# Will this change to a Trainium2 kernel pass its check?

The kernel runs 3 model parts in a row (switch, bloom560, glmedge) on the 8 cores of one Trainium2 chip. It is written with Tile and Bass and kept as a source tree under src/, which a build step joins into one file. The check builds it, runs it in the instruction-level simulator with the race detector on, and compares the outputs with a reference. The source before the change passes.

## The change

~~~diff
--- a/src/bloom560/attention.py
+++ b/src/bloom560/attention.py
@@ -32,18 +32,15 @@
     def sent(self, g, turned):
         out = self.k.a.mix2[64 * (g % 2) : 64 * (g % 2) + 64, :, 64 * (g // 2) : 64 * (g // 2) + 64]
         return out.rearrange("p s (b j) -> p b s j", b=2), turned.rearrange("p (b s j) -> p b s j", b=2, s=8)
-def attention(k, loads, biases):
+def attention(k, biases):
     k.dve.wait(k.nc.scalar, biases)
     k.dve.wait(k.nc.vector, biases)
     one, two = Projection(k, 0, (0, 1, 5, 7)), Projection(k, 1, (3, 1, 1, 3))
     one.project(K)
     one.project(Q)
     one.project(V)
-    def keys():
-        two.project(K, one.ticks[K])
-        k.pe.wait(k.nc.sync, k.pe.n)
-        loads()
     Attention(k, (one, two)).run({
-        1: one.turn, 3: keys, 4: lambda: two.project(Q), 5: lambda: two.project(V, two.ticks[K]), 6: lambda: two.turn(two.ticks[Q]),
+        1: one.turn, 3: lambda: two.project(K, one.ticks[K]), 4: lambda: two.project(Q),
+        5: lambda: two.project(V, two.ticks[K]), 6: lambda: two.turn(two.ticks[Q]),
     })
 
--- a/src/bloom560/outproj.py
+++ b/src/bloom560/outproj.py
@@ -17,7 +17,8 @@
     for lo, hi in HALVES:
         for r in range(8):
             last = nc.tensor.matmul(a.ps[:, lo:hi], a.got2[:, r, :], a.wo2[:, r, lo:hi], start=False, stop=r == 7, skip_group_check=True)
-        ticks.append(k.pe(last))
+            if r == 7 or not ticks:
+                ticks.append(k.pe(last))
     return ticks
 def norm(k, ticks):
     nc, a, pe, v, s, dve, act = k.nc, k.a, k.pe, k.nc.vector, k.nc.scalar, k.dve, k.act
--- a/src/bloom560/sections.py
+++ b/src/bloom560/sections.py
@@ -2,7 +2,7 @@
 from src.common.kernel import ACTF
 from src.common.norm import LN_EXP
 from src.common.order import finished, section
-from src.common.warm import touch, warm
+from src.common.warm import after, touch, warm
 from src.glmedge import front as glm_front
 from src.glmedge import load as glm_load
 from src.glmedge import mlp as glm_mlp
@@ -25,17 +25,19 @@
         pe="ps ident vrows wraw2 ba2 wext2 bx2 wqkv2 zall2_0 zall2_1 vt2 qa2 qb2 k2 p2 pt2 v2 nat2 zeros",
         act="ps zeros bias2 qa2 vt2 v2 s2 negm2 p2 pt2",
         dve="ps cols bias2 qb2 k2 alibi2 negm2 s2 pt2 rec2 nat2 mix2",
-        pool="strip3",
+        pool="strip3 zall2_1 seen",
     ):
         glm_front.constants(k)
-        def loads():
-            load.load_up(k, (2, 7))
-            load.load_row_biases(k)
-            load.load_down(k, range(4))
         touch(k, pe="wqkv2", act="qa2 vt2 v2 p2", dve="k2 qb2 s2 mix2")
         biases = prepare.biases(k)
         warm(k, 3, 8)
-        attention.attention(k, loads, biases)
+        after(k, k.nc.sync, "zall2_1")
+        load.load_up(k, (5, 6))
+        k.dve.wait(k.nc.sync, biases)
+        load.load_up(k, (2, 7))
+        load.load_row_biases(k)
+        load.load_down(k, range(5))
+        attention.attention(k, biases)
 def feed(k):
     nc = k.nc
     with section(
@@ -45,12 +47,12 @@
         dve="g3 g3f w3u",
     ):
         gain = glm_load.load_gain(k)
-        touch(k, pe="wo2 wu2_0 wu2_1 wu2_3 wu2_4 wu2_5 wu2_6 wd2_0 wd2_1", act="hid2", dve="z3 h3t")
+        touch(k, pe="wo2 wu2_0 wu2_3 wu2_5 wu2_6 wu2_2 wu2_7 wd2_0 wd2_1", act="hid2", dve="z3 h3t")
         outproj.begin(k)
         warm(k, 2, 3)
-        ticks = outproj.project(k)
-        k.pe.wait(nc.sync, ticks[0])
-        late = load.load_down(k, range(4, 8))
+        arrived, *ticks = outproj.project(k)
+        k.pe.wait(nc.sync, arrived)
+        late = load.load_down(k, range(5, 8))
         k.pe.wait(nc.sync, ticks[1])
         loaded = glm_load.load_gate_up(k) | {"g": gain}
         ready = outproj.norm(k, ticks)
--- a/src/common/constants.py
+++ b/src/common/constants.py
@@ -13,6 +13,7 @@
     ("ones", [128], BF),
     ("zeros", [512], BF),
     ("same16", [16], BF),
+    ("seen", [2], BF),
 )
 ALL = "ident flip below blocks ones zeros count pos16 counti"
 def build(k):
--- a/src/common/exchange.py
+++ b/src/common/exchange.py
@@ -31,8 +31,12 @@
     through_hbm = every is None
     every = k.nc.dram_tensor(f"{tile.display_name}_all", [8, 128, n], BF) if through_hbm else every
     rows = out[:, :].rearrange("(b r j) f -> b j r f", b=4, r=8)
-    sync.dma_start(out=rows[:, :, 0, :], in_=tile[:])
+    own = lambda: sync.dma_start(out=rows[:, :, 0, :], in_=tile[:])
+    if through_hbm:
+        own()
     def store(blocks):
+        if 0 in blocks and not through_hbm:
+            own()
         for b in blocks:
             part = every[1:, 32 * b : 32 * b + 32, :].rearrange("r j f -> j r f") if through_hbm else every[32 * b : 32 * b + 32, 1:, :]
             sync.dma_start(out=rows[b, :, 1:, :], in_=part)
--- a/src/common/warm.py
+++ b/src/common/warm.py
@@ -12,4 +12,7 @@
             last = eng.activation(column(name), k.a.zeros[:, 0:1], ACTF.Copy) if eng is nc.scalar else eng.memset(column(name), 0.0)
         if names:
             c.wait(eng, c(last))
+def after(k, engine, name):
+    g = k.nc.gpsimd
+    k.pool.wait(engine, k.pool(g.tensor_copy(k.a.seen[0:1, 0:1], k.a.first_column(name)[0:1, :])))
 
--- a/src/glmedge/mlp.py
+++ b/src/glmedge/mlp.py
@@ -20,7 +20,7 @@
 def turn(k):
     nc, a, act = k.nc, k.a, k.act
     ticks = []
-    for half, bank in enumerate((2, 7)):
+    for half, bank in enumerate((5, 6)):
         out = a.bank(bank, dtype=BF)[:, 0:512]
         for t in range(4):
             last = nc.tensor.transpose(out[:, 128 * t : 128 * t + 128], a.x4n[:, 4 * half + t :: KT], a.ident[:])
@@ -36,7 +36,7 @@
             for m in range(first, first + n):
                 out = a.bank(3 + 2 * i + first // 4)[:, 128 * (m % 4) : 128 * (m % 4) + 128]
                 for t in range(KT):
-                    act.wait(nc.tensor, turned[t // 4])
+                    act.wait(nc.tensor, turned[i or t // 4])
                     last = nc.tensor.matmul(out, w[:, 0, t, 128 * m : 128 * m + 128], a.x4[:, t, :], start=t == 0, stop=t == KT - 1)
             tick = pe(last)
             pe.wait(v if i else s, tick)
@@ -47,10 +47,12 @@
                 act.wait(v, gate)
                 ticks.append(dve(v.tensor_tensor(hid[:, lo:hi], a.gate3[:, lo:hi], a.bank(5 + first // 4)[:, 0 : hi - lo], op=ALU.mult)))
     return ticks
+def residual(k):
+    a = k.a
+    for n in range(4):
+        k.nc.tensor.matmul(a.bank(BANKS[n]), a.own3[0:32, :], a.y1b[0:32, 512 * (n % 2) : 512 * (n % 2) + 512], start=True, stop=False)
 def down(k, hid):
     nc, a, pe = k.nc, k.a, k.pe
-    for n in range(4):
-        last = nc.tensor.matmul(a.bank(BANKS[n]), a.own3[0:32, :], a.y1b[0:32, 512 * (n % 2) : 512 * (n % 2) + 512], start=True, stop=False)
     for n in range(4):
         for m in range(FT):
             k.dve.wait(nc.tensor, hid[m // 4])
--- a/src/glmedge/sections.py
+++ b/src/glmedge/sections.py
@@ -10,7 +10,8 @@
     ):
         k.nc.scalar.preload_act_table_set("silu_and_others")
         touch(k, pe="w3g wd3 own3 y1b", act="x4 gate3 part3")
-        warm(k, 3, 14)
+        mlp.residual(k)
+        warm(k, 3, 8)
         turned = mlp.turn(k)
         k.pe.wait(k.nc.sync, k.pe.n)
         warm(k, 3, 3)
--- a/src/switch/experts.py
+++ b/src/switch/experts.py
@@ -34,7 +34,7 @@
         ticks.append(dve(v.tensor_tensor(a.hid1[:, m, 0:SLOTS], a.relu1[:, m % 2, :], out[:, 256 : 256 + SLOTS], op=ALU.mult)))
         next(aside, None)
     return ticks
-def down(k, hid, zeros):
+def down(k, hid, zeros, got):
     nc, a, pe = k.nc, k.a, k.pe
     k.pool.wait(nc.tensor, zeros)
     done = []
@@ -42,6 +42,8 @@
         first, second = a.bank(low)[:, 0 : hi - lo], a.bank(high)[:, 0 : hi - lo]
         for m in range(FT):
             k.dve.wait(nc.tensor, hid[m])
+            if lo == 0 and m % 4 == 0:
+                nc.tensor.wait_ge(*got[m // 4])
             last = nc.tensor.matmul(first, a.hid1[:, m, 0:128], a.w_e_down[:, m, lo:hi], start=m == 0, stop=m == FT - 1)
         pe.wait(nc.scalar, pe(last))
         done.append((k.act, k.act(nc.scalar.copy(a.eo[:, 0, lo:hi], first))))
--- a/src/switch/load.py
+++ b/src/switch/load.py
@@ -14,11 +14,10 @@
             k.stream.load(wo1, wo1[rows, h::2, :], w[head, :, :, :])
 def load_own_tokens(k):
     k.stream.load(k.a.xo, k.a.xo[:], src(k.ins["switch_x"], k.pid_s * (32 * D), (256 * D, 4), (D, 32), (1, D)))
-def load_expert(k):
-    for name, tile in (("gate", k.a.w_e_gate), ("up", k.a.w_e_up), ("down", k.a.w_e_down)):
-        order = "e (k p) f -> p (e k) f" if name == "down" else "e (p k) f -> p (e k) f"
-        w = k.ins[f"switch_w_{name}"][bass.ds(k.pid_s, 1), :, :].rearrange(order, p=128)
-        n = tile.shape[1] // 3
-        for i in range(3):
-            k.stream.load(tile, tile[:, n * i : n * i + n, :], w[:, n * i : n * i + n, :])
+def load_expert(k, name):
+    tile = getattr(k.a, f"w_e_{name}")
+    order = "e (k p) f -> p (e k) f" if name == "down" else "e (p k) f -> p (e k) f"
+    w = k.ins[f"switch_w_{name}"][bass.ds(k.pid_s, 1), :, :].rearrange(order, p=128)
+    n = tile.shape[1] // 3
+    return [k.stream.load(tile, tile[:, n * i : n * i + n, :], w[:, n * i : n * i + n, :]) for i in range(3)]
 
--- a/src/switch/outproj.py
+++ b/src/switch/outproj.py
@@ -12,7 +12,8 @@
     for lo, hi in WIDE:
         for r in range(8):
             last = nc.tensor.matmul(a.ps[:, lo:hi], a.got1[:, r, :], a.wo1[:, r, lo:hi], start=False, stop=r == 7)
-        ticks.append(k.pe(last))
+            if r == 7 or not ticks:
+                ticks.append(k.pe(last))
     return ticks
 def select(k, ticks):
     nc, a, pe, act, dve = k.nc, k.a, k.pe, k.act, k.dve
--- a/src/switch/sections.py
+++ b/src/switch/sections.py
@@ -31,12 +31,11 @@
         load.load_own_tokens(k)
         route.load_gates(k)
         columns.direct(k, a.gm1, "switch_g_m", 6)
-        load.load_expert(k)
+        load.load_expert(k, "gate")
+        load.load_expert(k, "up")
         bloom_load.load_qkv(k, left_out)
         bloom_load.load_vectors(k)
         columns.load_turned(k)
-        bloom_load.load_out_projection(k)
-        bloom_load.load_up(k, (0,))
         k.pool.wait(nc.tensor, ident)
         ready, last = {}, {}
         for i in range(4):
@@ -90,7 +89,10 @@
         k.dve(k.nc.vector.tensor_copy(a.gm1f[:], a.gm1[:]))
         outproj.begin(k)
         touch(k, pe="wo1", act="sent", dve="h1", bank=6)
-        outproj.select(k, outproj.project(k))
+        arrived, *ticks = outproj.project(k)
+        k.pe.wait(k.nc.sync, arrived)
+        bloom_load.load_up(k, (0, 1))
+        outproj.select(k, ticks)
         finished(k, k.act, "sent")
         finished(k, k.dve, "sent")
         route.turn(k, route.receiver(k))
@@ -109,10 +111,12 @@
         ready = experts.compaction(k)
         warm(k, 5, 3)
         k.pe.wait(nc.sync, k.pe.n)
-        bloom_load.load_up(k, (1, 3, 4, 5, 6))
+        got_down = load.load_expert(k, "down")
+        bloom_load.load_out_projection(k)
+        bloom_load.load_up(k, (3, 4))
         aside = prepare.alongside(k)
         hid = experts.gate_up(k, ready, aside)
         for _ in aside:
             pass
-        experts.expand(k, hid, experts.down(k, hid, tail))
+        experts.expand(k, hid, experts.down(k, hid, tail, got_down))
 
~~~

## Review

Nothing has been printed yet apart from the change. This call asks which files make up the source tree, so that the placement of memory and the section rules can be found.

~~~text
$ wc -l src/*
    1 src/NAME
   48 src/bloom560/attention.py
    4 src/bloom560/config.py
   24 src/bloom560/front.py
   36 src/bloom560/load.py
   35 src/bloom560/mlp.py
   51 src/bloom560/outproj.py
   23 src/bloom560/plan.py
   57 src/bloom560/prepare.py
   34 src/bloom560/qkv.py
   68 src/bloom560/sections.py
  206 src/build.py
   40 src/common/arena.py
   16 src/common/columns.py
   43 src/common/constants.py
   44 src/common/exchange.py
   25 src/common/kernel.py
   16 src/common/norm.py
   32 src/common/order.py
   92 src/common/softmax.py
   21 src/common/stream.py
   14 src/common/warm.py
    3 src/glmedge/config.py
   32 src/glmedge/front.py
   13 src/glmedge/load.py
   69 src/glmedge/mlp.py
   16 src/glmedge/plan.py
   22 src/glmedge/sections.py
   29 src/main.py
   32 src/schedule.py
   31 src/switch/attention.py
   12 src/switch/combine.py
    6 src/switch/config.py
   69 src/switch/experts.py
   48 src/switch/fallback.py
   48 src/switch/front.py
   23 src/switch/load.py
   48 src/switch/outproj.py
   43 src/switch/plan.py
   56 src/switch/qkv.py
   70 src/switch/route.py
  117 src/switch/sections.py
 1717 total
~~~

The listing gave src/common/order.py among the shared files. This call asks what a section's owner lists enforce between engines.

~~~text
$ cat -n src/common/order.py | sed -n '1,32p'
1	from contextlib import contextmanager
2	class Counter:
3	    def __init__(self, tc, name, engine):
4	        self.sem, self.engine, self.n = tc.alloc_semaphore(name), engine, 0
5	        self.seen = {}
6	    def __call__(self, ins, by=1):
7	        ins.then_inc(self.sem, by)
8	        self.n += by
9	        return self.n
10	    def wait(self, engine, tick):
11	        if tick > self.seen.get(engine, 0):
12	            engine.wait_ge(self.sem, tick)
13	            self.seen[engine] = tick
14	    def reset(self):
15	        self.n, self.seen = 0, {}
16	def finished(k, counter, *names):
17	    k.early.setdefault((counter.sem, counter.n), []).extend(getattr(k.a, x)[:] for x in names)
18	@contextmanager
19	def section(k, name, **uses):
20	    counters = dict(pe=k.pe, act=k.act, dve=k.dve, pool=k.pool)
21	    for c in counters.values():
22	        c.reset()
23	    k.stream.reset()
24	    k.early, done = {}, {}
25	    with k.tc.tile_critical(name=name, done=done):
26	        yield
27	        for which, names in uses.items():
28	            c = counters[which]
29	            assert c.n, (name, which)
30	            done.setdefault((c.sem, c.n), []).extend(getattr(k.a, x)[:] for x in names.split())
31	        for key, tensors in (*k.early.items(), *k.stream.done.items()):
32	            done.setdefault(key, []).extend(tensors)
~~~

The listing gave src/bloom560/plan.py as a likely place of tile offsets. This call asks where the bloom560 tiles lie.

~~~text
$ cat -n src/bloom560/plan.py | sed -n '1,23p'
1	from src.common.arena import A0, BF, F32, W0, WD2, WO2, WQ2, WU2, stack
2	PLAN = {
3	    **{f"wd2_{c}": (WD2 + 8192 * c, [4, 1024], BF) for c in range(8)},
4	    **{f"wu2_{c}": (WU2 + 8192 * c, [4096], BF) for c in range(8)},
5	    **stack(WO2, ("wo2", [8, 1024], BF)),
6	    **stack(WQ2, ("wraw2", [3, 6, 128], BF), ("wqkv2", [6, 3, 128], BF), end=A0),
7	    **stack(WU2 + 16_384, ("wext2", [3, 6, 128], BF), end=WU2 + 21_504),
8	    **stack(W0 + 40_960, ("s2", [2, 1024], F32), ("p2", [2, 1024], BF), ("pt2", [2, 1024], BF), end=W0 + 57_344),
9	    **stack(W0 + 57_344, ("alibi2", [2, 1024], F32), end=WU2),
10	    **stack(
11	        A0,
12	        ("y0b", [768], BF), ("z2", [768], BF), ("z2t", [2, 6, 64], BF), ("qa2", [1024], BF), ("qb2", [1024], BF), ("k2", [1024], BF),
13	        ("vt2", [1024], BF), ("v2", [8, 2, 65], BF), ("nat2", [4, 64], BF), end=A0 + 22_016,
14	    ),
15	    **stack(A0 + 22_016, ("zall2_0", [8, 6, 64], BF), ("zall2_1", [8, 6, 64], BF), ("mix2", [8, 128], BF), ("got2", [8, 128], BF)),
16	    **stack(A0 + 22_016, ("hid2", [32, 128], BF), ("h3t", [8, 128], BF), ("z3", [1024], BF)),
17	    **stack(A0 + 38_944, ("y1b", [1024], BF), ("brow2", [2, 1024], BF), end=A0 + 45_088),
18	    **stack(
19	        A0 + 47_136,
20	        ("slope2", [2], BF), ("ga2", [6], BF), ("ba2", [6], BF), ("gx2", [6], BF), ("bx2", [6], BF), ("ga2f", [6], F32), ("gx2f", [6], F32),
21	        ("gm2", [8], BF), ("bm2", [8], BF), ("gm2f", [8], F32), ("bm2f", [8], F32), ("negm2", [16], F32), ("rec2", [8], F32), ("bias2", [4], F32), ("st2", [4, 6], F32), ("mv2", [2], F32), ("shift2", [1], F32), end=A0 + 48_160,
22	    ),
23	}
~~~

The listing gave src/switch/plan.py as a likely place of tile offsets. This call asks where the switch tiles lie.

~~~text
$ cat -n src/switch/plan.py | sed -n '1,43p'
1	from src.common.arena import A0, BF, F32, I32, WD2, WU2, stack
2	from src.switch.config import SLOTS
3	E0 = WD2
4	N0 = WU2 + 37_376
5	PLAN = {
6	    **stack(E0, ("w_e_gate", [6, 1536], BF), ("w_e_up", [6, 1536], BF), ("w_e_down", [12, 768], BF), end=WU2),
7	    **stack(N0, ("w_raw", [3, 6, 192], BF), ("w_qkv", [6, 3, 128], BF), ("wo1", [8, 768], BF), end=WU2 + 65_536),
8	    **stack(WU2 + 28_672, ("xo", [768], BF)),
9	    **stack(WU2 + 30_720, ("bias_a", [1920], BF), ("bias_b", [1408], BF), end=N0),
10	    **stack(A0, ("x1all", [8, 768], BF), ("h1t", [6, 1024], BF)),
11	    **stack(WU2 + 24_576, ("rb1", [1024], F32)),
12	    **stack(A0, ("s1", [2, 1024], F32), ("p1", [2, 1024], BF), ("pt1", [2, 1024], BF), ("nat1", [4, 64], BF)),
13	    **stack(A0 + 24_576, ("qa1", [1024], BF), ("k1", [1024], BF), ("v1", [8, 2, 65], BF), ("qb1", [512], BF), ("mix1", [8, 128], BF), ("got1", [8, 128], BF)),
14	    **stack(
15	        A0 + 35_872,
16	        ("sel", [2, 128], BF), ("comb", [2, 128], BF), ("compact", [2, 256], BF), ("expand", [2, 2, 128], BF),
17	        ("sent_in", [2, 768], BF), ("back_in", [2, 768], BF),
18	    ),
19	    **stack(WU2 + 21_504, ("junk_v", [768], BF), ("junk_s", [768], BF)),
20	    **stack(
21	        A0,
22	        ("h1", [768], BF), ("sent", [2, 768], BF), ("hc", [6, SLOTS], BF), ("hid1", [12, 192], BF), ("eo", [2, 768], BF),
23	        ("back", [2, 768], BF), ("relu1", [2, SLOTS], F32), end=A0 + 22_016,
24	    ),
25	    **stack(
26	        A0 + 48_160,
27	        ("r1", [8], F32), ("r1h", [8], BF), ("r1l", [8], BF), ("negm1", [12], F32), ("rec1", [4], F32), ("rr", [8], F32), ("rhl", [2], BF), end=A0 + 48_640,
28	    ),
29	}
30	FALLBACK = stack(
31	    A0 + 18_912,
32	    ("fh", [768], BF), ("ft", [6, 128], BF), ("facc", [768], F32), ("fw", [2, 6, 128], BF), ("fd", [768], BF), ("frelu", [128], F32),
33	    ("fhid", [128], BF), ("fgate", [1], F32), ("fterm", [2, 768], BF), end=A0 + 35_872,
34	)
35	ROUTE = stack(
36	    WU2 + 61_184,
37	    ("count", [256], F32),
38	    ("pos16", [2, 16], F32),
39	    ("row16", [2], F32),
40	    ("counti", [256], I32),
41	    ("gown", [8], BF), ("gownf", [8], F32), ("gall", [8, 8], BF), ("mown", [8], BF), ("mall", [8, 8], BF), ("mine", [8], BF), ("mexp", [8, 16], BF),
42	    ("rank", [8], F32), ("val", [2, 2], F32), ("nrow", [2], F32), ("nrowb", [2], BF), ("cnt", [64], F32), ("selg", [2, 128], BF), ("ncmax", [12], F32), ("flag", [2], I32), end=WU2 + 65_536,
43	)
~~~

The plans show wext2 inside wu2_2, wo1 crossing wu2_5 to wu2_7, and s2 starting at 40960, exactly the end of wd2_4. The GLM residual is moved ahead of the warm matmuls. This call asks what the GLM banks and products look like for the moved residual.

~~~text
$ cat -n src/glmedge/mlp.py | sed -n '1,69p'
1	from src.common.arena import BF
2	from src.common.kernel import ACTF, ALU
3	from src.glmedge.config import FT, KT
4	BANKS = (0, 1, 2, 7)
5	def fold(k, loaded, name, tiles):
6	    a, v, dve = k.a, k.nc.vector, k.dve
7	    if "g" in loaded:
8	        for ticket in loaded.pop("g"):
9	            v.wait_ge(*ticket)
10	        dve.wait(v, dve(v.tensor_copy(a.g3f[:], a.g3[:])))
11	    for ticket in loaded.pop(name, ()):
12	        v.wait_ge(*ticket)
13	    w = a.w3g if name == "gate" else a.w3u
14	    for t in tiles:
15	        last = v.tensor_scalar_mul(w[:, 0, t, :], w[:, 0, t, :], a.g3f[:, 0, t : t + 1])
16	    dve.wait(v, dve(last))
17	    for t in tiles:
18	        last = v.scalar_tensor_tensor(w[:, 0, t, :], w[:, 1, t, :], a.g3f[:, 1, t : t + 1], w[:, 0, t, :], op0=ALU.mult, op1=ALU.add)
19	    dve(last)
20	def turn(k):
21	    nc, a, act = k.nc, k.a, k.act
22	    ticks = []
23	    for half, bank in enumerate((2, 7)):
24	        out = a.bank(bank, dtype=BF)[:, 0:512]
25	        for t in range(4):
26	            last = nc.tensor.transpose(out[:, 128 * t : 128 * t + 128], a.x4n[:, 4 * half + t :: KT], a.ident[:])
27	        k.pe.wait(nc.scalar, k.pe(last))
28	        ticks.append(act(nc.scalar.copy(a.x4[:, 4 * half : 4 * half + 4, :], out.rearrange("p (k r) -> p k r", k=4))))
29	    return ticks
30	def gate_up(k, turned):
31	    nc, a, pe, v, s, dve, act = k.nc, k.a, k.pe, k.nc.vector, k.nc.scalar, k.dve, k.act
32	    hid = a.hid3[:].rearrange("p m t -> p (m t)")
33	    ticks = []
34	    for i, w in enumerate((a.w3g, a.w3u)):
35	        for first, n in ((0, 4), (4, 2)):
36	            for m in range(first, first + n):
37	                out = a.bank(3 + 2 * i + first // 4)[:, 128 * (m % 4) : 128 * (m % 4) + 128]
38	                for t in range(KT):
39	                    act.wait(nc.tensor, turned[t // 4])
40	                    last = nc.tensor.matmul(out, w[:, 0, t, 128 * m : 128 * m + 128], a.x4[:, t, :], start=t == 0, stop=t == KT - 1)
41	            tick = pe(last)
42	            pe.wait(v if i else s, tick)
43	            lo, hi = 128 * first, 128 * (first + n)
44	            if i == 0:
45	                gate = act(s.activation(a.gate3[:, lo:hi], a.bank(3 + first // 4)[:, 0 : hi - lo], ACTF.Silu))
46	            else:
47	                act.wait(v, gate)
48	                ticks.append(dve(v.tensor_tensor(hid[:, lo:hi], a.gate3[:, lo:hi], a.bank(5 + first // 4)[:, 0 : hi - lo], op=ALU.mult)))
49	    return ticks
50	def down(k, hid):
51	    nc, a, pe = k.nc, k.a, k.pe
52	    for n in range(4):
53	        last = nc.tensor.matmul(a.bank(BANKS[n]), a.own3[0:32, :], a.y1b[0:32, 512 * (n % 2) : 512 * (n % 2) + 512], start=True, stop=False)
54	    for n in range(4):
55	        for m in range(FT):
56	            k.dve.wait(nc.tensor, hid[m // 4])
57	            last = nc.tensor.matmul(a.bank(BANKS[n]), a.hid3[:, m, :], a.wd3[:, m, 512 * n : 512 * n + 512], start=False, stop=m == FT - 1)
58	        eng, c, copy = (nc.vector, k.dve, nc.vector.tensor_copy) if n % 2 else (nc.scalar, k.act, nc.scalar.copy)
59	        pe.wait(eng, pe(last))
60	        c(copy(a.part3[:, 512 * n : 512 * n + 512], a.bank(BANKS[n])))
61	def add_up(k):
62	    nc, a, pe = k.nc, k.a, k.pe
63	    for n in range(4):
64	        cols, out = slice(512 * n, 512 * n + 512), a.bank(BANKS[n])[0:16, :]
65	        tick = pe(nc.tensor.matmul(out, a.same16[:], a.parts3[:, cols], start=True, stop=True))
66	        eng, c, copy = (nc.vector, k.dve, nc.vector.tensor_copy) if n % 2 else (nc.scalar, k.act, nc.scalar.copy)
67	        pe.wait(eng, tick)
68	        c(copy(a.y2b[0:16, cols], out))
69	    return tick
~~~

The GLM residual keeps banks 0, 1, 2 and 7, turn moves to 5 and 6, and up writes 5 and 6 after turned[1]. The new attend waits on biases and then loads wu2_2 and wu2_7. This call asks which engine reads wext2 and when relative to the biases tick.

~~~text
$ cat -n src/bloom560/prepare.py | sed -n '1,57p'
1	from src.bloom560.config import BIG, KIN
2	from src.common import columns
3	from src.common.arena import BF
4	from src.common.kernel import ACTF, ALU
5	def zero(k):
6	    a, g = k.a, k.nc.gpsimd
7	    for tile in (a.gx2, a.bx2):
8	        g.memset(tile[:], 0.0)
9	    return k.pool(g.memset(a.wext2[:, :, 4:6, :], 0.0))
10	def pad(k):
11	    a, v = k.a, k.nc.vector
12	    v.memset(a.qa2[64:128, :], 0.0)
13	    v.memset(a.qb2[0:64, :], 0.0)
14	    k.dve(v.memset(a.v2[:, :, :, 64:65], 1.0))
15	def alongside(k):
16	    a, g, v, s, pool, dve, act = k.a, k.nc.gpsimd, k.nc.vector, k.nc.scalar, k.pool, k.dve, k.act
17	    ints = a.alibi2[:, 1, :].bitcast(a.counti.dtype)
18	    pool.wait(v, pool(g.iota(ints, pattern=[[1, 1024]], base=-896, channel_multiplier=-1)))
19	    dve.wait(v, dve(v.tensor_scalar_mul(a.alibi2[:, 0, :], ints, a.slope2[:, 0:1])))
20	    yield
21	    scaled = dve(v.tensor_scalar_mul(a.alibi2[:, 1, :], ints, a.slope2[:, 1:2]))
22	    yield
23	    dve.wait(g, scaled)
24	    for h in range(2):
25	        out = a.alibi2[:, h, :]
26	        last = g.affine_select(out=out, in_=out, pattern=[[-1, 1024]], compare_op=ALU.is_ge, fill=-BIG, base=896, channel_multiplier=1)
27	    pool(last)
28	    for f, b in ((a.ga2f, a.ga2), (a.gx2f, a.gx2), (a.gm2f, a.gm2)):
29	        v.tensor_copy(f[:], b[:])
30	    cast = dve(v.tensor_copy(a.bm2f[:], a.bm2[:]))
31	    dve.wait(s, cast)
32	    dve.wait(v, cast)
33	    scaled = None
34	    for t in range(KIN + 1):
35	        if scaled is not None:
36	            act.wait(v, scaled)
37	            out = a.wqkv2[0:43, t - 1, :, :]
38	            dve(v.scalar_tensor_tensor(out, a.wext2[0:43, :, t - 1, :], a.gx2f[0:43, t - 1 : t], out, op0=ALU.mult, op1=ALU.add))
39	        if t < KIN:
40	            scaled = act(s.activation(a.wqkv2[:, t, :, :], a.wraw2[:, :, t, :], ACTF.Copy, scale=a.ga2f[:, t : t + 1]))
41	        yield
42	def biases(k):
43	    nc, a, v, pe, dve = k.nc, k.a, k.nc.vector, k.pe, k.dve
44	    pe.wait(v, pe(columns.turn(k, a.bank(7))))
45	    cols = dve(v.tensor_copy(a.cols[:], a.bank(7).bitcast(BF)[:, 0 : columns.NT]))
46	    dve.wait(nc.tensor, cols)
47	    for m in range(3):
48	        out = a.bank(7)[:, m : m + 1]
49	        for t in range(KIN):
50	            nc.tensor.matmul(out, a.wraw2[:, m, t, :], a.ba2[:, t : t + 1], start=t == 0, stop=False)
51	        for t in range(KIN):
52	            last = nc.tensor.matmul(out, a.wext2[0:43, m, t, :], a.bx2[0:43, t : t + 1], start=False, stop=t == KIN - 1)
53	    pe.wait(v, pe(last))
54	    dve.wait(v, cols)
55	    at = columns.AT["bloom560_b_q"]
56	    dve.wait(v, dve(v.tensor_tensor(a.bias2[:, 0:3], a.bank(7)[:, 0:3], a.cols[:, at : at + 3], op=ALU.add)))
57	    return dve(v.tensor_scalar(a.bias2[:, 3:4], a.bias2[:, 0:1], 0.125, None, op0=ALU.mult))
~~~

attend now loads wd2_4 itself, so late holds chunks 5 to 7. This call asks how mlp.down picks its tickets and whether chunk 4 would be missing.

~~~text
$ cat -n src/bloom560/mlp.py | sed -n '1,35p'
1	from src.bloom560.config import FT, KT
2	from src.bloom560.outproj import HALVES, row_bias
3	from src.common.columns import turned
4	from src.common.kernel import ACTF
5	def up(k, ready):
6	    nc, a, pe, act, s = k.nc, k.a, k.pe, k.act, k.nc.scalar
7	    ticks = []
8	    for g in range(FT // 4):
9	        bank = a.bank(3 + g % 4)
10	        if g >= 4:
11	            act.wait(nc.tensor, ticks[g - 4])
12	        for m in range(4 * g, 4 * g + 4):
13	            for t in range(KT):
14	                if g == 0:
15	                    ready[t][0].wait(nc.tensor, ready[t][1])
16	                w = getattr(a, f"wu2_{t}")
17	                last = nc.tensor.matmul(bank[:, 128 * (m % 4) : 128 * (m % 4) + 128], w[:, 128 * m : 128 * m + 128], a.h3t[:, t, :], start=t == 0, stop=t == KT - 1)
18	        pe.wait(s, pe(last))
19	        for m in range(4 * g, 4 * g + 4):
20	            last = s.activation(a.hid2[:, m, :], bank[:, 128 * (m % 4) : 128 * (m % 4) + 128], ACTF.Gelu_apprx_tanh, bias=turned(a, "bloom560_b_up", m))
21	        ticks.append(act(last))
22	    return ticks
23	def down(k, ticks, late):
24	    nc, a = k.nc, k.a
25	    done = []
26	    for lo, hi in HALVES:
27	        row_bias(k, 1, lo)
28	        for m in range(FT):
29	            k.act.wait(nc.tensor, ticks[m // 4])
30	            if lo == 0 and m % 4 == 0 and m // 4 in late:
31	                nc.tensor.wait_ge(*late[m // 4])
32	            w = getattr(a, f"wd2_{m // 4}")
33	            last = nc.tensor.matmul(a.ps[:, lo:hi], a.hid2[:, m, :], w[:, m % 4, lo:hi], start=False, stop=m == FT - 1, skip_group_check=True)
34	        done.append(k.pe(last))
35	    return done
~~~

bloom560 mlp.down waits only for chunks that are in late, so chunk 4 is left to section marks. The expert down projection now waits on got[m // 4] when lo is 0. This call asks what reads w_e_down before or beside that wait, and in what column order the halves run.

~~~text
$ cat -n src/switch/experts.py | sed -n '1,69p'
1	from src.common.kernel import ACTF, ALU, chain
2	from src.switch.config import FT, KT, SLOTS
3	from src.switch.outproj import WIDE
4	def compaction(k):
5	    nc, a, pe = k.nc, k.a, k.pe
6	    ticks = []
7	    for bank, tiles in ((2, (0, 1)), (3, (2, 3)), (4, (4,)), (7, (5,))):
8	        outs = {t: a.bank(bank)[:, 256 * (t % 2) : 256 * (t % 2) + SLOTS] for t in tiles}
9	        for t in tiles:
10	            last = chain(nc, outs[t], ((a.sent_in[:, h, t::KT], a.compact[:, h, 0:SLOTS]) for h in range(2)))
11	        on_act = bank in (2, 4)
12	        eng, c = (nc.scalar, k.act) if on_act else (nc.vector, k.dve)
13	        pe.wait(eng, pe(last))
14	        for t in tiles:
15	            scale = a.gm1f[:, t : t + 1]
16	            ins = nc.scalar.activation(a.hc[:, t, :], outs[t], ACTF.Copy, scale=scale) if on_act else nc.vector.tensor_scalar_mul(a.hc[:, t, :], outs[t], scale)
17	            ticks.append((c, c(ins)))
18	    return ticks
19	def gate_up(k, ready, aside):
20	    nc, a, pe, dve, v, s = k.nc, k.a, k.pe, k.dve, k.nc.vector, k.nc.scalar
21	    ticks = []
22	    for c, tick in ready:
23	        c.wait(nc.tensor, tick)
24	    for m in range(FT):
25	        out, cols = a.bank((5, 6, 4, 7)[m % 4]), slice(128 * m, 128 * m + 128)
26	        if m >= 4:
27	            dve.wait(nc.tensor, ticks[m - 4])
28	        chain(nc, out[:, 0:SLOTS], ((a.w_e_gate[:, t, cols], a.hc[:, t, :]) for t in range(KT)))
29	        tick = pe(chain(nc, out[:, 256 : 256 + SLOTS], ((a.w_e_up[:, t, cols], a.hc[:, t, :]) for t in range(KT))))
30	        pe.wait(s, tick)
31	        if m >= 2:
32	            dve.wait(s, ticks[m - 2])
33	        k.act.wait(v, k.act(s.activation(a.relu1[:, m % 2, :], out[:, 0:SLOTS], ACTF.Relu)))
34	        ticks.append(dve(v.tensor_tensor(a.hid1[:, m, 0:SLOTS], a.relu1[:, m % 2, :], out[:, 256 : 256 + SLOTS], op=ALU.mult)))
35	        next(aside, None)
36	    return ticks
37	def down(k, hid, zeros):
38	    nc, a, pe = k.nc, k.a, k.pe
39	    k.pool.wait(nc.tensor, zeros)
40	    done = []
41	    for (lo, hi), low, high in zip(WIDE, (2, 3), (4, 7)):
42	        first, second = a.bank(low)[:, 0 : hi - lo], a.bank(high)[:, 0 : hi - lo]
43	        for m in range(FT):
44	            k.dve.wait(nc.tensor, hid[m])
45	            last = nc.tensor.matmul(first, a.hid1[:, m, 0:128], a.w_e_down[:, m, lo:hi], start=m == 0, stop=m == FT - 1)
46	        pe.wait(nc.scalar, pe(last))
47	        done.append((k.act, k.act(nc.scalar.copy(a.eo[:, 0, lo:hi], first))))
48	        for m in range(FT):
49	            part = second[64 * (m % 2) : 64 * (m % 2) + 64, :]
50	            last = nc.tensor.matmul(part, a.hid1[:, m, 128:192], a.w_e_down[:, m, lo:hi], start=m < 2, stop=m >= FT - 2)
51	        pe.wait(nc.vector, pe(last))
52	        done.append((k.dve, k.dve(nc.vector.tensor_copy(a.eo[:, 1, lo:hi], second))))
53	    return done
54	def expand(k, hid, done):
55	    nc, a, pe, dve = k.nc, k.a, k.pe, k.dve
56	    dve.wait(nc.tensor, hid[FT - 1])
57	    for (lo, hi), ready, banks in zip(WIDE, (done[:2], done[2:]), ((5, 6), (3, 3))):
58	        for c, tick in ready:
59	            c.wait(nc.tensor, tick)
60	        for h in range(2):
61	            out = a.bank(banks[h])[:, (hi - lo) * h * (lo > 0) : (hi - lo) * (h * (lo > 0) + 1)]
62	            last = chain(nc, out, ((a.expand[:, s, h, :], a.eo[:, s, lo:hi]) for s in range(2)))
63	            if lo == 0:
64	                eng, c, copy = (nc.vector, dve, nc.vector.tensor_copy) if h else (nc.scalar, k.act, nc.scalar.copy)
65	                pe.wait(eng, pe(last))
66	                c(copy(a.back[:, h, lo:hi], out))
67	        if lo:
68	            pe.wait(nc.scalar, pe(last))
69	            k.act(nc.scalar.copy(a.back[:, :, lo:hi], a.bank(3).rearrange("p (h f) -> p h f", h=2)))
~~~

Attend now overwrites wu2_2, where wext2 lies, after the biases tick. This call asks whether the projections read wext2 or the memory of wu2_5 to wu2_7.

~~~text
$ cat -n src/bloom560/qkv.py | sed -n '1,34p'
1	from src.bloom560.config import KIN
2	from src.common.arena import BF
3	from src.common.kernel import ACTF, ALU, chain
4	Q, K, V, TURNED = range(4)
5	class Projection:
6	    def __init__(self, k, c, banks):
7	        self.k, self.c, self.banks, self.ticks = k, c, banks, {}
8	    def project(self, m, free=()):
9	        k, a, c, nc, v, s = self.k, self.k.a, self.c, self.k.nc, self.k.nc.vector, self.k.nc.scalar
10	        z = (a.zall2_1 if c else a.zall2_0)[:].rearrange("p r k (b j) -> p k b r j", b=2)
11	        for counter, tick in free:
12	            counter.wait(nc.tensor, tick)
13	        cols, bank, head_a, head_b = slice(512 * c, 512 * c + 512), a.bank(self.banks[m]), slice(0, 64), slice(64, 128)
14	        k.pe.wait(s, k.pe(chain(nc, bank.rearrange("p (b r j) -> p b r j", b=2, r=8), ((a.wqkv2[:, i, m, :], z[:, i, :, :, :]) for i in range(KIN)))))
15	        if m == V:
16	            self.ticks[V] = [(k.act, k.act(s.activation(a.vt2[:, cols], bank, ACTF.Identity, bias=a.bias2[:, 2:3])))]
17	            return
18	        k.pe.wait(v, k.pe.n)
19	        if m == K:
20	            self.ticks[K] = [(k.dve, k.dve(v.tensor_scalar(a.k2[:, cols], bank, a.bias2[:, 1:2], None, op0=ALU.add)))]
21	            return
22	        one = k.act(s.activation(a.qa2[head_a, cols], bank[head_a, :], ACTF.Identity, bias=a.bias2[head_a, 3:4], scale=0.125))
23	        two = k.dve(v.tensor_scalar(a.qb2[head_b, cols], bank[head_b, :], a.bias2[head_b, 0:1], 0.125, op0=ALU.add, op1=ALU.mult))
24	        self.ticks[Q] = [(k.act, one), (k.dve, two)]
25	    def turn(self, free=()):
26	        k, a, c, nc = self.k, self.k.a, self.c, self.k.nc
27	        for counter, tick in (*free, *self.ticks[V]):
28	            counter.wait(nc.tensor, tick)
29	        vt = a.bank(self.banks[TURNED], dtype=BF)[:, 0:512]
30	        for i in range(4):
31	            last = nc.tensor.transpose(vt[:, 128 * i : 128 * i + 128], a.vt2[:, 512 * c + 128 * i : 512 * c + 128 * i + 128], a.ident[:])
32	        k.pe.wait(nc.scalar, k.pe(last))
33	        out = a.v2[:, 4 * c : 4 * c + 4, :, 0:64]
34	        self.ticks[TURNED] = [(k.act, k.act(nc.scalar.copy(out, vt.rearrange("p (i h e) -> p i h e", i=4, h=2))))]
~~~

Section lists in src/common/order.py hand the counts to tile_critical as completion marks for tiles. This call asks which page of docs/ states how done marks, entry waits and clears of a critical section work.

~~~text
$ grep -rnE 'done=|tile_critical' docs
(library or docs, not printed)
~~~

The grep in docs/ pointed to programming-models/02-tile.md, lines 118 to 160, for sections with done. This call asks at which instruction a section's engines wait for earlier users, and what happens with tiles that are left out of done.

~~~text
$ cat -n docs/trainium-docs/programming-models/02-tile.md | sed -n '118,166p'
(library or docs, not printed)
~~~

The page 02-tile.md says that in a section with done=, Tile makes the body's instructions wait for what came earlier on their tensors. At a body's edges it also orders accesses to two tensors that alloc_sbuf_tensor_at put on the same bytes with different name arguments. The open question is whether the changed kernel passes.

## Verdict

1. The change moves weight loads between sections, adds a first PE tick to both output projections, and moves the GLM residual and turn banks.
2. wu2_2 shares bytes with wext2. Formerly PE's tick guarded the load. Now sync waits for biases; that DVE tick follows pe.wait(v, pe(last)) after the wext2 matmuls (prepare.py 51 to 57). The projections read wqkv2. Closed.
3. wd2_4 ends at 40960, where s2 starts, so the load of wd2_4 in attend is disjoint from it. wd2_5 to wd2_7 load in feed; by 02-tile.md, at the edges of a body with done= Tile orders accesses to tensors that share bytes, where alloc_sbuf_tensor_at placed them with different name arguments. mlp.down tests membership in late. Closed.
4. wu2_0 and wu2_1 fill the bytes from WU2 to WU2 + 16384, where wext2 starts; junk_v lies higher. wu2_5 to wu2_7 cover wo1 and ROUTE tiles of earlier sections. Closed by the same rule.
5. w_e_down is loaded and read in one section; PE waits on got[0..2] at m = 0, 4, 8, matching slices of four. Closed.
6. GLM: the residual holds banks 0, 1, 2, 7; turn uses 5, 6; up writes these after turned[1]. Closed.
7. Pool's copy into seen is listed in done. The weightiest risk, item 2, holds.

Forecast: passes.

## The check

~~~text
tile_stack_switch_bloom560_glmedge.py: 40 modules, 1569 lines
Relative error of output 0 in the simulator: 4.050e-03
Relative error of output 1 in the simulator: 6.743e-03
Relative error of output 2 in the simulator: 7.995e-03
1 passed
~~~

## What the pass rests on

The check passed with relative errors 4.050e-03, 6.743e-03 and 7.995e-03. The pass does not show which wait carries it. This call asks whether the sync wait for the biases tick in src/bloom560/sections.py is what keeps the load of wu2_2 behind PE's reads of wext2 on the same bytes.

The wait k.dve.wait(k.nc.sync, biases) holds the load of wu2_2 until PE's matmuls on wext2 in prepare.biases are done. wext2 lies at WU2 + 16384, the start of wu2_2. Both accesses stand in one section body, where Tile adds no waits between them. Without the wait, the tick wait left to sync before this load in the changed body is the one for the Pool copy of zall2_1, which nothing read ties to those matmuls. The DMA write of wu2_2 should then be unordered with PE's read of wext2, a data race.

~~~diff
--- a/src/bloom560/sections.py
+++ b/src/bloom560/sections.py
@@ -33,7 +33,6 @@
         warm(k, 3, 8)
         after(k, k.nc.sync, "zall2_1")
         load.load_up(k, (5, 6))
-        k.dve.wait(k.nc.sync, biases)
         load.load_up(k, (2, 7))
         load.load_row_biases(k)
         load.load_down(k, range(5))
~~~

Data race: the race detector likely raises RaceCondition between the DMA that loads wu2_2 and PE's matmul reads of wext2 in src/bloom560/prepare.py line 52, inside the bloom_attention section.

~~~text
tile_stack_switch_bloom560_glmedge.py: 40 modules, 1568 lines
E   concourse.bass_interp.WorkerRaceCondition: Worker process crashed during simulation: 1 (exit code 1), 2 (exit code 1), 3 (exit code 1), 4 (exit code 1), 5 (exit code 1), 6 (exit code 1), 7 (exit code 1), 8 (exit code 1)
E   Worker 1 raised bass_rust.RaceCondition: Single-core race (core 0)
E   WRITE(timed_kernel/wu2_2_190) without proper synchronization with prior op READ(timed_kernel/wext2_199) which is PE instruction #659, but this WRITE is only synchronized with PE instructions through #650. The current op is SDMA packets on HWDGE queue of SP (qSPDynamicHW) engines 0,1,2,3,4,5,6,7,8,9,10,11,12,13,14,15 (#60 on engine 0).
E   Prior Instruction I-2006 :  PE Matmult wait:S[load6]>=48 out=[dt.float32@ps_set+3584:[[4096, 128], [1, 1]]] in=[dt.bfloat16@timed_kernel/bx2_226_set:[[6, 43], [1, 1]], dt.bfloat16@timed_kernel/wext2_199_set:[[2304, 43], [1, 128]]] start_tensor_calc=False stop_tensor_calc=False tile_size=(64, 128) tile_position=(0, 0)  layer=timed_kernel
E   Current Instruction I-2053 :  SP DMACopy wait:S[DMAHOSTGEN1_88]>=16 out=[dt.bfloat16@timed_kernel/wu2_2_190_set:[[4096, 128], [1, 4096]]] in=[dt.bfloat16@bloom560_w_up_set+8192:[[32768, 128], [1, 4096]]] queue=qSPDynamicHW mode=Copy oob_is_err=True cce_op=AluOpType.bypass single_packet=False ant_dge_precooked=True  update:S[load12]+=16 layer=timed_kernel
E   Prior READ AP: PhysicalAccessPattern(ap=[[2304, 43], [1, 128]], offset=0, dtype=dt.bfloat16, dynamic_ap_info=None, memref='timed_kernel/wext2_199', memsetref='timed_kernel/wext2_199_set', shape_register=None, bass_ap=None)
E   Current WRITE AP: PhysicalAccessPattern(ap=[[4096, 128], [1, 4096]], offset=0, dtype=dt.bfloat16, dynamic_ap_info=None, memref='timed_kernel/wu2_2_190', memsetref='timed_kernel/wu2_2_190_set', shape_register=None, bass_ap=None)
E   Shadow view of prior READ:1019
E   Shadow view of current WRITE:1158
E   Prior Instruction Traceback:
E     File "test_sim_stack_switch_bloom560_glmedge.py", line 1161, in test_tile_stack_switch_bloom560_glmedge
E       _rtest()
E     File "test_sim_stack_switch_bloom560_glmedge.py", line 867, in test_tile_stack_switch_bloom560_glmedge
E       _ret = tile_stack_switch_bloom560_glmedge_kernel(tc, ins, outs)
E     File "src/main.py:29, in tile_stack_switch_bloom560_glmedge_kernel
E       schedule__run(k)
E     File "src/schedule.py:21, in schedule__run
E       bloom560_sections__attend(k)
E     File "src/bloom560/sections.py:32, in bloom560_sections__attend
E       biases = bloom560_prepare__biases(k)
E     File "src/bloom560/prepare.py:52, in bloom560_prepare__biases
E       last = nc.tensor.matmul(out, a.wext2[0:43, m, t, :], a.bx2[0:43, t : t + 1], start=False, stop=t == bloom560_config__KIN - 1)
E   Current Instruction Traceback:
E     File "test_sim_stack_switch_bloom560_glmedge.py", line 1161, in test_tile_stack_switch_bloom560_glmedge
E       _rtest()
E     File "test_sim_stack_switch_bloom560_glmedge.py", line 867, in test_tile_stack_switch_bloom560_glmedge
E       _ret = tile_stack_switch_bloom560_glmedge_kernel(tc, ins, outs)
E     File "src/main.py:29, in tile_stack_switch_bloom560_glmedge_kernel
E       schedule__run(k)
E     File "src/schedule.py:21, in schedule__run
E       bloom560_sections__attend(k)
E     File "src/bloom560/sections.py:36, in bloom560_sections__attend
E       bloom560_load__load_up(k, (2, 7))
E     File "src/bloom560/load.py:29, in bloom560_load__load_up
E       k.stream.load(tile, tile[:], w[:, c, :])
E     File "src/common/stream.py:15, in load
E       self.queue.dma_start(out=out, in_=in_).then_inc(sem, 16)
E   caused by RuntimeError: in instruction I-2053: OpDebugInfo(OpDebugInfoData { op_name: None, tensorizer_id: None, filename: Some("tile_stack_switch_bloom560_glmedge.py"), lineno: Some(92), bass_funcname: Some("common_stream__Stream.load"), kernel_name: Some("test_tile_stack_switch_bloom560_glmedge:timed_kernel"), 
E   (The other workers' errors are in this exception's `raised`, and on stderr.)
1 failed
~~~

## Why

In src/bloom560/plan.py, wext2 starts at WU2 + 16384, where wu2_2 starts too. The changed attend in src/bloom560/sections.py loads wu2_2 behind k.dve.wait(k.nc.sync, biases). That DVE tick comes after pe.wait(v, pe(last)) in src/bloom560/prepare.py, so it follows the matmuls on wext2. With the wait, the check passed; with that wait alone removed, it failed with RaceCondition, naming the write of wu2_2 and PE's read of wext2. The runs do not isolate the other parts of the change, such as the got_down waits or the moved GLM banks. To carry away: the wu2_2 load held where sync first waited for a tick later than the last wext2 matmul, PE's own before the change and DVE's after it, and raced where sync had neither.

Read before the verdict: src/common/order.py:1-32, src/bloom560/plan.py:1-23, src/switch/plan.py:1-43, src/glmedge/mlp.py:1-69, src/bloom560/prepare.py:1-57, src/bloom560/mlp.py:1-35, src/switch/experts.py:1-69, src/bloom560/qkv.py:1-34, docs/trainium-docs/programming-models/02-tile.md:118-166.
